# Will this change to a Trainium2 kernel pass its check?

The kernel runs 3 model parts in a row (gemma1b, dsv2, olmo1) on the 8 cores of one Trainium2 chip. It is written with Tile and Bass and kept as a source tree under src/, which a build step joins into one file. The check builds it, runs it in the instruction-level simulator with the race detector on, and compares the outputs with a reference. The source before the change passes.

## The change

~~~diff
--- a/src/common/norms.py
+++ b/src/common/norms.py
@@ -15,17 +15,25 @@
 def squares(k, src, ready, sq):
     k.act.wait(ready)
     return activate(k, sq, src, ACT.Square)
-def token_scale(k, sq, ready, scale, dim, bank, ones=None, on_pool=False):
+def token_scale(k, sq, ready, scale, dim, bank, ones=None):
     pieces = [sq[:, i, :] for i in range(sq.shape[1])]
     sums, t = column_sums(k, bank, pieces, ones or k.sb["ones"][:], [ready, k.m["ones"]])
-    if on_pool:
-        return scale_on_pool(k, scale, sums, t, dim, bank)
     k.act.wait(t, k.m["eps"])
     c = k.banks.free[bank] = rsqrt(k, scale, scale, sums, 1.0 / dim, k.sb["eps"][:])
     return c
-def scale_on_pool(k, scale, sums, ready, dim, bank):
-    k.dve.wait(ready)
-    a = k.banks.free[bank] = ts(k.dve, scale, sums, 1.0 / dim, ALU.mult, 1e-6, ALU.add)
+def pooled_start(k, sq, ready, total, dim, bank):
+    n = sq.shape[-1]
+    out = k.banks.acc(bank, n, 1)
+    k.pe.wait(ready, k.m["ones"], k.banks.free[bank])
+    for i in range(sq.shape[1]):
+        t = mm(k, out, sq[:, i, :], k.sb["ones"][:, 0:1], i == 0, i == sq.shape[1] - 1, mark=i == sq.shape[1] - 1)
+    k.dve.wait(t)
+    a = k.banks.free[bank] = ts(k.dve, total, out, 1.0 / dim, ALU.mult, 1e-6, ALU.add)
     k.pool.wait(a, k.m["eps"])
-    return tt(k.pool, scale, scale, k.sb["minus_half"][:].to_broadcast(list(scale.shape)), ALU.pow)
+    return tt(k.pool, total, total, k.sb["minus_half"][0:n, :], ALU.pow)
+def pooled_end(k, total, ready, bank):
+    n = total.shape[0]
+    out = k.banks.acc(bank, 128, n)
+    k.pe.wait(ready, k.m["ident_f"], k.banks.free[bank])
+    return out, mm(k, out, total.to_broadcast([n, 128]), k.sb["ident_f"][0:n, 0:n], True, True, mark=True)
 
--- a/src/gemma1b/inputs.py
+++ b/src/gemma1b/inputs.py
@@ -15,6 +15,8 @@
         batch = Batch(k, k.act, f"x{i}")
         batch.load(k.sb["x_tok"][:, i, :], x[:, i, :])
         k.m.setdefault("x", []).append(batch.mark())
+def load_last_x(k):
+    k.m["x"].append(k.stream.load(k.sb["x_tok"][:, 2, :], k.ins["gemma1b_x"][256:384, :]))
 def _by_row(k, name):
     return k.sb[name][:], k.ins[f"gemma1b_{name}"].rearrange("(p k) c -> p k c", k=KT)
 def load_keys(k):
@@ -23,8 +25,11 @@
     k.m["w_k"] = batch.mark()
 def load_qkv(k, name, after=()):
     k.m[name] = k.stream.load(*_by_row(k, name), after)
-def load_tables(k, after):
-    k.m["cos"] = [k.stream.load(k.sb[name][:], k.ins[f"gemma1b_{name}"].rearrange("(i p) d -> p i d", p=128), after) for name in ("cos", "sin")]
+def load_tables(k):
+    batch = Batch(k, k.act, "cos")
+    for name in ("cos", "sin"):
+        batch.load(k.sb[name][:], k.ins[f"gemma1b_{name}"].rearrange("(i p) d -> p i d", p=128))
+    k.m["cos"] = batch.mark()
 def load_x48(k):
     x, x48 = k.ins["gemma1b_x"], k.sb["x48"]
     k.m["x48"] = [k.stream.load(x48[16 * g : 16 * g + 16, :], x[bass.ds(k.sp_pid * 16 + 128 * g, 16), :]) for g in range(GROUPS)]
--- a/src/gemma1b/out.py
+++ b/src/gemma1b/out.py
@@ -1,5 +1,5 @@
 from src.common.kit import ALU, F32
-from src.common.norms import over_tiles, over_tokens, squares, token_scale
+from src.common.norms import over_tiles, over_tokens, pooled_end, pooled_start, squares, token_scale
 from src.common.ops import act_copy, copy, mm, tt
 from src.gemma1b.attend import ROWS
 from src.gemma1b.config import D, EACH, KT, OWN
@@ -44,43 +44,64 @@
     c = token_scale(k, sq, k.m["norm sq", g], scale, D, bank)
     k.dve.wait(k.m["norm gained", g], c)
     return tt(k.dve, yg, yg, over_tiles(scale, KT), ALU.mult)
-def first_norm(k, a, y_bank, bank):
-    sb, first, count, on_pool = k.sb, 2 * a, 2 - a, a == 1
+def _natural(x, count):
+    return x.rearrange("p k (g t r) -> p g k t r", g=count, r=2)
+def _gain_first(k, a, y_bank):
+    sb, first, count = k.sb, 2 * a, 2 - a
     cols = slice(EACH * first, EACH * (first + count))
     y = k.banks.acc(y_bank, 128, 2 * KT * 8 * count).rearrange("p (r k g t) -> p g k t r", r=2, k=KT, g=count)
-    natural = lambda x: x[:, :, cols].rearrange("p k (g t r) -> p g k t r", g=count, r=2)
-    if a == 0:
-        sb.tiny("n_scale", [128, OWN], F32)
-    sq = [squares(k, y[:, i], k.m["y_attn", a], natural(sb["nsq"])[:, i]) for i in range(count)]
+    sq = [squares(k, y[:, i], k.m["y_attn", a], _natural(sb["nsq"][:, :, cols], count)[:, i]) for i in range(count)]
     gain = k.g["g_a2"].unsqueeze(2).unsqueeze(3).to_broadcast([128, KT, EACH // 2, 2])
     k.dve.wait(sq, k.m["gains"])
     for i in range(count):
-        k.m["norm gained", first + i] = k.banks.free[y_bank] = tt(k.dve, natural(sb["yg"])[:, i], y[:, i], gain, ALU.mult)
-    c = token_scale(k, sb["nsq"][:, :, cols], sq, sb["n_scale"][:, cols], D, bank, on_pool=on_pool)
-    for i in range(count):
-        k.m["scale1", first + i] = c
-def second_start(k, g):
+        out = _natural(sb["yg"][:, :, cols], count)[:, i]
+        k.m["norm gained", first + i] = k.banks.free[y_bank] = tt(k.dve, out, y[:, i], gain, ALU.mult)
+    return sq, cols
+def first_norm(k, y_bank, bank):
+    sq, cols = _gain_first(k, 0, y_bank)
+    scale = k.sb.tiny("n_scale", [128, OWN], F32)[:, cols]
+    k.m["scale1"] = token_scale(k, k.sb["nsq"][:, :, cols], sq, scale, D, bank)
+def second_start(k, g, scale=None, ready=None):
     sb, t, (_, yg) = k.sb, own(g), norm_room(k, g)
-    k.dve.wait(k.m["norm gained", g], k.m["scale1", g])
-    a = tt(k.dve, yg, yg, over_tiles(sb["n_scale"][:, t], KT), ALU.mult)
+    k.dve.wait(k.m["norm gained", g], ready or k.m["scale1"])
+    a = tt(k.dve, yg, yg, over_tiles(sb["n_scale"][:, t] if scale is None else scale, KT), ALU.mult)
     k.dve.wait(a, k.m["xo"])
-    a = k.m["x1", g] = tt(k.dve, sb["x1"][:, :, t], yg, sb["xo"][:, :, t], ALU.add)
-    k.dve.wait(a)
+    b = k.m["x1", g] = tt(k.dve, sb["x1"][:, :, t], yg, sb["xo"][:, :, t], ALU.add)
+    k.dve.wait(b)
     k.m["x1 gained", g] = tt(k.dve, yg, sb["x1"][:, :, t], over_tokens(k.g["g_m"], EACH), ALU.mult)
+    return a
 def second_squares(k, g):
     k.m["x1 sq", g] = squares(k, k.sb["x1"][:, :, own(g)], k.m["x1", g], norm_room(k, g)[0])
+def _send(k, g, scale, ready):
+    k.dve.wait(k.m["x1 gained", g], ready)
+    a = tt(k.dve, k.sb[f"h_src{g}"][:], norm_room(k, g)[1], over_tiles(scale, KT), ALU.mult)
+    k.m["hT", g] = k.exchange.gather(k.sb[f"hT{g}"][:], k.sb[f"h_src{g}"][:], "R p k t -> S p R k t", after=[a])
+    return a
 def second_end(k, g, bank):
-    sb, (sq, yg), scale = k.sb, norm_room(k, g), k.sb["n_scale"][:, own(g)]
-    c = token_scale(k, sq, k.m["x1 sq", g], scale, D, bank, on_pool=g == 2)
-    k.dve.wait(k.m["x1 gained", g], c)
-    a = tt(k.dve, sb[f"h_src{g}"][:], yg, over_tiles(scale, KT), ALU.mult)
-    k.m["hT", g] = k.exchange.gather(sb[f"hT{g}"][:], sb[f"h_src{g}"][:], "R p k t -> S p R k t", after=[a])
+    scale = k.sb["n_scale"][:, own(g)]
+    _send(k, g, scale, token_scale(k, norm_room(k, g)[0], k.m["x1 sq", g], scale, D, bank))
 def residual(k, y_bank, banks):
-    first_norm(k, 0, y_bank, banks[0])
+    first_norm(k, y_bank, banks[0])
     second_start(k, 0)
     second_squares(k, 0)
     second_start(k, 1)
     second_end(k, 0, banks[1])
     second_squares(k, 1)
     second_end(k, 1, banks[2])
+def late_residual(k, step, y_bank, bank):
+    sb = k.sb
+    if step == 0:
+        total = sb.tiny("n_total", [EACH, 1], F32)[:]
+        over_heads(k, 1, y_bank)
+        sq, cols = _gain_first(k, 1, y_bank)
+        k.m["late scale"] = pooled_start(k, sb["nsq"][:, :, cols], sq, total, D, bank)
+    elif step == 1:
+        scale, t = pooled_end(k, sb["n_total"][:], k.m["late scale"], bank)
+        k.banks.free[bank] = second_start(k, 2, scale, t)
+        second_squares(k, 2)
+    elif step == 2:
+        k.m["late scale"] = pooled_start(k, norm_room(k, 2)[0], k.m["x1 sq", 2], sb["n_total"][:], D, bank)
+    else:
+        scale, t = pooled_end(k, sb["n_total"][:], k.m["late scale"], bank)
+        k.banks.free[bank] = _send(k, 2, scale, t)
 
--- a/src/phases/attention.py
+++ b/src/phases/attention.py
@@ -1,6 +1,5 @@
 from src.common import act_tables, consts
 from src.common.warm import warm
-from src.dsv2 import fold
 from src.dsv2 import inputs as d_inputs
 from src.gemma1b import attend, inputs, out, qkv, tables, turn_x
 def first_loads(k):
@@ -11,16 +10,19 @@
     inputs.load_x(k, 1)
     inputs.load_head_gains(k)
     inputs.load_keys(k)
-    inputs.load_x(k, 2)
+    inputs.load_tables(k)
     act_tables.use(k, "exp")
     consts.fill(k)
     inputs.load_own(k)
     inputs.pad(k)
     consts.load_gains(k)
+    consts.load_rotation(k)
+    d_inputs.load_small(k)
+    consts.load_tables(k)
     k.exchange.prime()
-    inputs.load_tables(k, k.m["x"][0])
-    inputs.load_qkv(k, "w_q")
+    inputs.load_qkv(k, "w_q", k.m["x"][1])
     inputs.load_qkv(k, "w_v")
+    inputs.load_last_x(k)
     inputs.load_out(k)
     for k0 in (0, 3, 6):
         inputs.load_up(k, "w_gate", 0, k0, k0 + 3)
@@ -68,21 +70,19 @@
     qkv.project(k, "k", 2)
     attend.turn_probs(k, 0, 5)
     attend.mix(k, 0, 7)
+    out.partial(k, 0, ((0, 0, 3, False), (2, 3, 3, True), (3, 6, 3, False)))
+def second_queries(k):
     turn_x.token_scales(k, 2, 3)
     qkv.rotate(k, "k", 2, 1)
-    out.partial(k, 0, ((0, 0, 3, False), (2, 3, 3, True), (3, 6, 3, False)))
-def second_queries(k):
     turn_x.own_ew(k, 1, 7)
     tables.build_queries(k, 1, 1)
     qkv.project(k, "q", 1)
+    consts.turn_gains(k, 5)
     qkv.turn_rotated(k, "k", 2, 1)
     qkv.rotate(k, "q", 1, 0)
     qkv.project(k, "v", 2)
     qkv.values(k, 2)
     turn_x.own_x(k, 0)
-    consts.load_rotation(k)
-    d_inputs.load_small(k)
-    consts.turn_gains(k, 5)
     qkv.turn_rotated(k, "q", 1, 0)
 def gemma1b_attention(k):
     first_loads(k)
@@ -91,8 +91,6 @@
     for part, name, after in ((1, "w_gate", k.m["w parts", 0].ready), (1, "w_up", ())):
         inputs.load_up(k, name, part, 0, 9, after)
     second_queries(k)
-    consts.load_tables(k)
-    fold.turn_tables(k, 7)
     out.over_heads(k, 0, 0)
     out.residual(k, 0, (6, 7, 1))
     attend.scores(k, 1, 3)
--- a/src/phases/mlp.py
+++ b/src/phases/mlp.py
@@ -17,10 +17,11 @@
     return {
         0: [lambda: attend.turn_probs(k, 1, 4), lambda: attend.mix(k, 1, 5)],
         1: [lambda: out.partial(k, 1, ((6, 0, 5, False), (7, 5, 4, True)))],
-        5: [lambda: out.over_heads(k, 1, 4), lambda: out.first_norm(k, 1, 4, 5)],
-        6: [lambda: out.second_start(k, 2), lambda: out.second_squares(k, 2)],
-        7: [lambda: out.second_end(k, 2, 6)],
-        8: [lambda: d_inputs.pad(k, [k.m["x1", 2], k.m["y_attn", 1]]), lambda: d_inputs.zero_down(k)],
+        3: [lambda: fold.turn_tables(k, 7)],
+        9: [lambda: out.late_residual(k, 0, 4, 5)],
+        10: [lambda: out.late_residual(k, 1, 4, 5)],
+        11: [lambda: out.late_residual(k, 2, 4, 5)],
+        13: [lambda: out.late_residual(k, 3, 4, 5)],
     }.get(n, [])
 def gemma1b_mlp(k):
     up = lambda g, j: mlp.up_tile(k, g, j, UP[j % 2])
@@ -32,10 +33,12 @@
         for i in {7: (0,), 8: (1, 2), 9: (3, 4), 10: (5,), 11: (6,), 12: (7,), 13: (8,)}.get(n, ()):
             fold.fold_tile(k, "wkv", i)
     act_tables.use(k, "exp")
+    d_inputs.pad(k, [k.m["x1", 2], k.m["y_attn", 1]])
     for n, bank in enumerate((4, 5, 6, 7, 4, 5)):
         mlp.down_part(k, n // 3, n % 3, bank, n % 3 == 1)
         if n > 2:
             fold.fold_tile(k, "wq", n - 3)
+    d_inputs.zero_down(k)
     fold.fold_lift(k)
     late(0)
     finish.start(k, 0, 7)
~~~

## Review

The diff moves loads of tables, x tile 2 and rotation, replaces the Pool norm with pooled_start and pooled_end, and moves fold.turn_tables, pad and zero_down. Which files does src hold?

~~~text
$ wc -l src/*
    1 src/NAME
  206 src/build.py
    3 src/common/act_tables.py
   37 src/common/arena.py
   10 src/common/banks.py
   85 src/common/consts.py
   28 src/common/exchange.py
   16 src/common/finished.py
   34 src/common/kit.py
   29 src/common/lanes.py
   30 src/common/norms.py
   28 src/common/ops.py
   23 src/common/softmax.py
   16 src/common/stream.py
    7 src/common/warm.py
   32 src/dsv2/attend.py
    9 src/dsv2/config.py
   42 src/dsv2/fold.py
   33 src/dsv2/inputs.py
   37 src/dsv2/lift.py
   66 src/dsv2/mlp.py
   51 src/dsv2/out.py
   29 src/dsv2/plan.py
   53 src/dsv2/project.py
   11 src/dsv2/rows.py
   40 src/gemma1b/attend.py
   10 src/gemma1b/config.py
   39 src/gemma1b/finish.py
   60 src/gemma1b/inputs.py
   61 src/gemma1b/mlp.py
   85 src/gemma1b/out.py
   28 src/gemma1b/plan.py
   59 src/gemma1b/qkv.py
   20 src/gemma1b/tables.py
   67 src/gemma1b/turn_x.py
   31 src/main.py
   57 src/olmo1/attend.py
    3 src/olmo1/config.py
   14 src/olmo1/inputs.py
   14 src/olmo1/keys.py
   19 src/olmo1/out.py
   16 src/olmo1/plan.py
   47 src/olmo1/project.py
  100 src/phases/attention.py
   83 src/phases/dsv2.py
    4 src/phases/keys.py
   88 src/phases/last.py
   61 src/phases/mlp.py
   13 src/schedule.py
 1935 total
~~~

What does consts.py load and on which queue or engine, and where does turn_gains wait?

~~~text
$ cat -n src/common/consts.py | sed -n '1,80p'
1	import ml_dtypes
2	import numpy as np
3	from src.common.kit import ALU, BF, F32
4	from src.common.lanes import Mark
5	from src.common.ops import copy, ts, turn
6	NEVER = -(2.0**100)
7	GAINS = [("g_a2", "gemma1b_g_a2", 9), ("g_m", "gemma1b_g_m", 9), ("g_m2", "gemma1b_g_m2", 9), ("d_a", "dsv2_g_a", 16), ("d_c", "dsv2_g_c", 4), ("d_m", "dsv2_g_m", 2), ("o_a", "olmo1_g_a", 16)]
8	def half_swap(width):
9	    m = np.zeros((128, 128), np.float32)
10	    for c in range(128):
11	        base, at = c // width * width, c % width
12	        if at < width // 2:
13	            m[base + at + width // 2, c] = -1.0
14	        else:
15	            m[base + at - width // 2, c] = 1.0
16	    return m
17	def tables():
18	    t = np.arange(128)
19	    return {"swap64": half_swap(64), "twice": np.tile(np.eye(64), (2, 2)),
20	            "swap_twice": np.tile(half_swap(64)[:64, :64], (2, 2)), "swap128": half_swap(128),
21	            "tri": np.where(t[:, None] >= t[None, :], 0.0, NEVER)}
22	def inline(k, name, array):
23	    return k.nc.inline_tensor(array.astype(ml_dtypes.bfloat16), name=f"c_{name}")
24	class Batch:
25	    def __init__(self, k, lane, name):
26	        self.lane, self.sem, self.count = lane, k.tc.alloc_semaphore(name), 0
27	    def load(self, out, in_):
28	        self.lane.eng.dma_start(out=out, in_=in_).then_inc(self.sem, 16)
29	        self.count += 16
30	    def mark(self):
31	        return Mark(self.sem, self.count)
32	def load_ident(k):
33	    ident = k.sb.tiny("ident", [128, 128], BF)
34	    batch = Batch(k, k.act, "ident")
35	    batch.load(ident[:], inline(k, "ident", np.eye(128))[:, :])
36	    k.c["ident"], k.m["ident"] = ident[:], batch.mark()
37	def load_gain(k):
38	    batch = Batch(k, k.act, "g_a raw")
39	    batch.load(k.sb.tiny("g_a raw", [128, 9], BF)[:], k.ins["gemma1b_g_a"].rearrange("(p k) -> p k", k=9))
40	    k.m["g_a raw"] = batch.mark()
41	def load_tables(k):
42	    parts = tables()
43	    table, batch = k.sb.tiny("tables", [128, len(parts), 128], BF), Batch(k, k.pool, "tables")
44	    batch.load(table[:], inline(k, "tables", np.concatenate(list(parts.values()), axis=1)).rearrange("p (n c) -> p n c", c=128))
45	    k.c.update({name: table[:, i, :] for i, name in enumerate(parts)})
46	    k.m["tables"] = batch.mark()
47	def fill(k):
48	    nc, sb = k.nc, k.sb
49	    for name, value in (("ones", 1.0), ("twos", 2.0), ("over512", 2.0**-9), ("over2048", 2.0**-11)):
50	        k.m[name] = k.pool.done(nc.gpsimd.memset(sb.tiny(name, [128, 128], BF)[:], value))
51	    nc.gpsimd.memset(sb.tiny("minus_half", [128, 1], F32)[:], -0.5)
52	    k.m["eps"] = k.pool.done(nc.gpsimd.memset(sb.tiny("eps", [128, 1], F32)[:], 1e-6))
53	def first_gain(k):
54	    k.g["g_a"] = k.sb.tiny("g_a", [128, 9], F32)[:]
55	    k.dve.wait(k.m["g_a raw"])
56	    k.m["g_a"] = ts(k.dve, k.g["g_a"], k.sb["g_a raw"][:], 1.0, ALU.add)
57	    k.dve.wait(k.m["ident"])
58	    k.m["ident_f"] = copy(k.dve, k.sb.tiny("ident_f", [128, 128], F32)[:], k.c["ident"])
59	def load_gains(k):
60	    batch, at = Batch(k, k.pool, "consts2"), 0
61	    raw = k.sb.tiny("gains_raw", [sum(n for _, _, n in GAINS) + 2, 128], BF)
62	    for _, name, n in GAINS:
63	        batch.load(raw[at : at + n, :], k.ins[name].rearrange("(k p) -> k p", p=128))
64	        at += n
65	    k.gains_batch = batch, at
66	def load_rotation(k):
67	    batch, at = k.gains_batch
68	    raw = k.sb["gains_raw"]
69	    for i, name in enumerate(("olmo1_cos", "olmo1_sin")):
70	        for half in (0, 64):
71	            batch.load(raw[at + i : at + i + 1, half : half + 64], k.ins[name][:, :])
72	    k.m["consts2"] = batch.mark()
73	def turn_gains(k, bank):
74	    raw, at = k.sb["gains_raw"], 0
75	    rows = raw.shape[0]
76	    k.pe.wait(k.m["ident"], k.m["consts2"], k.banks.free[bank])
77	    t = turn(k, k.banks.turn(bank, 128, rows), raw[:], k.c["ident"][0:rows, 0:rows], mark=True)
78	    g, src = k.sb.tiny("gains", [128, rows], F32), k.banks.turn(bank, 128, rows)
79	    k.dve.wait(t)
80	    ts(k.dve, g[:, 0:27], src[:, 0:27], 1.0, ALU.add)
~~~

Lines read show Batch (consts.py 24 to 31) owning one semaphore. What count does stream.load reach in stream.py, and does one semaphore serve several loads?

~~~text
$ cat -n src/common/stream.py | sed -n '1,16p'
1	from src.common.lanes import Mark
2	def tiles(dram, k0, k1, p=128):
3	    return dram[p * k0 : p * k1, :].rearrange("(k p) c -> p k c", p=p)
4	class Stream:
5	    def __init__(self, k, depth=16):
6	        self.k, self.depth, self.count = k, depth, 0
7	        self.ring = [k.tc.alloc_semaphore(f"stream{i}") for i in range(depth)]
8	    def load(self, out, in_, after=()):
9	        sp = self.k.sp
10	        sp.wait(after)
11	        turn, slot = divmod(self.count, self.depth)
12	        self.count += 1
13	        if turn:
14	            sp.wait(Mark(self.ring[slot], 16 * turn))
15	        sp.eng.dma_start(out=out, in_=in_).then_inc(self.ring[slot], 16)
16	        return Mark(self.ring[slot], 16 * (turn + 1))
~~~

The diff moves load calls of attention.py and drops the x tile 2 load from the Activation queue. What is the order of the calls within the phases of attention.py?

~~~text
$ cat -n src/phases/attention.py | sed -n '1,80p'
1	from src.common import act_tables, consts
2	from src.common.warm import warm
3	from src.dsv2 import fold
4	from src.dsv2 import inputs as d_inputs
5	from src.gemma1b import attend, inputs, out, qkv, tables, turn_x
6	def first_loads(k):
7	    k.read_core_index()
8	    consts.load_ident(k)
9	    inputs.load_x(k, 0)
10	    consts.load_gain(k)
11	    inputs.load_x(k, 1)
12	    inputs.load_head_gains(k)
13	    inputs.load_keys(k)
14	    inputs.load_x(k, 2)
15	    act_tables.use(k, "exp")
16	    consts.fill(k)
17	    inputs.load_own(k)
18	    inputs.pad(k)
19	    consts.load_gains(k)
20	    k.exchange.prime()
21	    inputs.load_tables(k, k.m["x"][0])
22	    inputs.load_qkv(k, "w_q")
23	    inputs.load_qkv(k, "w_v")
24	    inputs.load_out(k)
25	    for k0 in (0, 3, 6):
26	        inputs.load_up(k, "w_gate", 0, k0, k0 + 3)
27	    inputs.load_x48(k)
28	    for k0 in (0, 3, 6):
29	        inputs.load_up(k, "w_up", 0, k0, k0 + 3)
30	def turn_and_project_keys(k):
31	    warm(k, 8, 5)
32	    consts.first_gain(k)
33	    turn_x.pick(k)
34	    turn_x.token_squares(k, 0)
35	    for kt in range(3):
36	        turn_x.turn_tile(k, kt)
37	    for kt in range(3, 9):
38	        turn_x.turn_tile(k, kt)
39	        qkv.keys(k, kt - 3)
40	        if kt == 4:
41	            tables.spread_gains(k, 1)
42	            turn_x.token_squares(k, 1)
43	        if kt > 4:
44	            tables.build_keys(k, 1, kt - 5)
45	    for kt in range(6, 9):
46	        qkv.keys(k, kt)
47	def first_queries(k):
48	    turn_x.token_scales(k, 0, 2)
49	    qkv.rotate(k, "k", 0, 0)
50	    qkv.project(k, "q", 0)
51	    turn_x.own_ew(k, 0, 7)
52	    qkv.rotate(k, "k", 1, 1)
53	    qkv.turn_rotated(k, "k", 0, 0)
54	    tables.build_queries(k, 1, 0)
55	    qkv.turn_rotated(k, "k", 1, 1)
56	    qkv.rotate(k, "q", 0, 0)
57	    turn_x.token_squares(k, 2)
58	    qkv.project(k, "v", 0)
59	    qkv.values(k, 0)
60	    qkv.project(k, "v", 1)
61	    turn_x.turn_rest(k, 0, 6)
62	    turn_x.turn_rest(k, 1, 4)
63	    qkv.turn_rotated(k, "q", 0, 0)
64	    qkv.values(k, 1)
65	    attend.scores(k, 0, 2)
66	    turn_x.turn_rest(k, 2, 6)
67	    attend.softmax(k, 0, 2)
68	    qkv.project(k, "k", 2)
69	    attend.turn_probs(k, 0, 5)
70	    attend.mix(k, 0, 7)
71	    turn_x.token_scales(k, 2, 3)
72	    qkv.rotate(k, "k", 2, 1)
73	    out.partial(k, 0, ((0, 0, 3, False), (2, 3, 3, True), (3, 6, 3, False)))
74	def second_queries(k):
75	    turn_x.own_ew(k, 1, 7)
76	    tables.build_queries(k, 1, 1)
77	    qkv.project(k, "q", 1)
78	    qkv.turn_rotated(k, "k", 2, 1)
79	    qkv.rotate(k, "q", 1, 0)
80	    qkv.project(k, "v", 2)
~~~

In mlp.py of phases the diff moves the late steps 5, 6 and 7 to 9, 10, 11 and 13, and takes step 8 (pad and zero_down) out of the table. Which banks do up_tile and the down parts use at each step number?

~~~text
$ cat -n src/phases/mlp.py | sed -n '1,61p'
1	from src.common import act_tables
2	from src.dsv2 import fold
3	from src.dsv2 import inputs as d_inputs
4	from src.gemma1b import attend, finish, inputs, mlp, out
5	UP = ((0, 2), (1, 3))
6	def stream_for_dsv2(k):
7	    d_inputs.load_kv(k, [k.m["hT", 1].ready, k.m["kr", "q", 1], k.m["xo"]])
8	    inputs.load_down(k, 0, 3)
9	    inputs.load_down(k, 3, 7)
10	    d_inputs.load_tiles(k, "w_q", 0, 16)
11	    d_inputs.load_tiles(k, "w_lift", 0, 4)
12	    d_inputs.load_tiles(k, "w_o", 0, 16)
13	def gemma1b_down(k, g, banks=(0, 1, 2)):
14	    for c in range(3):
15	        mlp.down_part(k, g, c, banks[c], c == 1)
16	def last_queries(k, n):
17	    return {
18	        0: [lambda: attend.turn_probs(k, 1, 4), lambda: attend.mix(k, 1, 5)],
19	        1: [lambda: out.partial(k, 1, ((6, 0, 5, False), (7, 5, 4, True)))],
20	        5: [lambda: out.over_heads(k, 1, 4), lambda: out.first_norm(k, 1, 4, 5)],
21	        6: [lambda: out.second_start(k, 2), lambda: out.second_squares(k, 2)],
22	        7: [lambda: out.second_end(k, 2, 6)],
23	        8: [lambda: d_inputs.pad(k, [k.m["x1", 2], k.m["y_attn", 1]]), lambda: d_inputs.zero_down(k)],
24	    }.get(n, [])
25	def gemma1b_mlp(k):
26	    up = lambda g, j: mlp.up_tile(k, g, j, UP[j % 2])
27	    late = lambda j: mlp.late_tile(k, 2, j, UP[j % 2])
28	    for n, (g, j) in enumerate([(g, j) for js in (range(4), range(4, 7)) for g in (0, 1) for j in js]):
29	        up(g, j)
30	        for step in last_queries(k, n):
31	            step()
32	        for i in {7: (0,), 8: (1, 2), 9: (3, 4), 10: (5,), 11: (6,), 12: (7,), 13: (8,)}.get(n, ()):
33	            fold.fold_tile(k, "wkv", i)
34	    act_tables.use(k, "exp")
35	    for n, bank in enumerate((4, 5, 6, 7, 4, 5)):
36	        mlp.down_part(k, n // 3, n % 3, bank, n % 3 == 1)
37	        if n > 2:
38	            fold.fold_tile(k, "wq", n - 3)
39	    fold.fold_lift(k)
40	    late(0)
41	    finish.start(k, 0, 7)
42	    fold.fold_tile(k, "wq", 3)
43	    late(1)
44	    finish.end(k, 0, 4)
45	    fold.fold_tile(k, "wq", 4)
46	    late(2)
47	    finish.send(k, 0, 5)
48	    fold.fold_tile(k, "wq", 5)
49	    late(3)
50	    finish.start(k, 1, 6)
51	    fold.fold_tile(k, "wq", 6)
52	    late(4)
53	    finish.end(k, 1, 7)
54	    fold.fold_tile(k, "wq", 7)
55	    fold.fold_tile(k, "wq", 8)
56	    late(5)
57	    finish.send(k, 1, 4)
58	    late(6)
59	    act_tables.use(k, "gelu")
60	    mlp.late_act(k, 2)
61	    act_tables.use(k, "exp")
~~~

The hazards are early load_small, table and rotation bytes; x tile 2 on SP; pad and zero_down after fold_tile; bank 4, 5, 7 reuse; n_total reuse. Lines 16 to 24 of mlp.py put pad and zero_down at step 8, and the change puts pad behind fold_tile wkv. Which banks, tiles and marks does fold.py use in turn_tables, fold_tile and fold_lift?

~~~text
$ cat -n src/dsv2/fold.py | sed -n '1,42p'
1	from src.common.kit import ACT, ALU, BF
2	from src.common.ops import activate, copy, stt, ts, turn
3	def _pairs(out, src, temp):
4	    if out.shape[1] == 192:
5	        return [(out, src, temp)]
6	    by_head = lambda a: a.rearrange("p (h c) -> p h c", h=2)
7	    return [(by_head(out[:, 0:256]), by_head(src)[:, :, 0:128], by_head(temp)[:, :, 0:128]),
8	            (by_head(out[:, 256:384]), by_head(src)[:, :, 128:192], by_head(temp)[:, :, 128:192])]
9	def fold_tile(k, what, j):
10	    sb, dve, g = k.sb, k.dve, k.g["d_a"]
11	    dest, raw, n = sb[f"d_{what}"], sb[f"d_{what}_raw"], {"wkv": 192, "wq": 384}[what]
12	    temp = sb["fold"][:, 0:n]
13	    dve.wait(k.m.get(f"d_{what}_raw"), k.m.get(("loaded", f"d_{what}_raw")), k.m["gains"], k.m.get("folded"))
14	    if j < 7:
15	        a = ts(dve, temp, raw[:, j + 9, :], g[:, j + 9 : j + 10], ALU.mult)
16	        dve.wait(a)
17	    for out, src, t in _pairs(dest[:, j, :], raw[:, j, :], temp):
18	        if j < 7:
19	            a = stt(dve, out, src, g[:, j : j + 1], t, ALU.mult, ALU.add)
20	        else:
21	            a = ts(dve, out, src, g[:, j : j + 1], ALU.mult)
22	    k.m["folded"] = k.m[f"d_{what}"] = a
23	def fold_lift(k):
24	    k.act.wait(k.m["loaded", "d_lift"], k.m["gains"])
25	    for j in range(4):
26	        k.m["d_lift"] = activate(k, k.sb["d_lift"][:, j, :], k.sb["d_lift"][:, j, :], ACT.Copy, scale=k.g["d_c"][:, j : j + 1])
27	def turn_tables(k, bank):
28	    wide = k.sb["fold"][:].bitcast(BF)[:, 0:512].rearrange("p (a b c d) -> p a b c d", a=2, b=2, c=4)
29	    k.pool.wait(k.m["dsv2_small"])
30	    for at, name in enumerate(("cos", "sin")):
31	        for i in (0, 1):
32	            a = copy(k.pool, wide[:, at, i], k.sb[f"d_{name}"][:, i, :].unsqueeze(1).to_broadcast([128, 4, 32]))
33	    k.pe.wait(a, k.banks.free[bank])
34	    for at in (0, 1):
35	        for i in (0, 1):
36	            src = wide[:, at, i].rearrange("p a b -> p (a b)")
37	            t = turn(k, k.banks.turn(bank, 128, 128, 256 * at + 128 * i), src, k.c["ident"], mark=i == 1)
38	    k.act.wait(t)
39	    from_psum = lambda name, at: k.act.done(k.nc.scalar.copy(k.sb[name][:], k.banks.turn(bank, 128, 256, at)))
40	    from_psum("d_cosT", 0)
41	    k.m["d_tables"] = k.banks.free[bank] = from_psum("d_sinT", 256)
42	    k.m["folded"] = t
~~~

At which offsets of which zones does gemma1b/plan.py lay x_tok, nsq, yg, xo, x1, cos, sin and the weights?

~~~text
$ cat -n src/gemma1b/plan.py | sed -n '1,28p'
1	from src.common.kit import BF, F32
2	from src.gemma1b.config import EACH, FF, GROUPS, KT, OWN, PAD
3	BLOCK = 8704
4	def place(k):
5	    row = k.sb.row
6	    row("A", 0, ("x_tok", [128, 3, 1152], BF), ("xT", [128, 9, 384], BF), ("w_k", [128, 9, 256], BF), ("w_v", [128, 9, 256], BF),
7	        ("w_q", [128, 9, 256], BF), ("w_o", [128, 2, 1152], BF),
8	        *((f"w_{way}{a}", [128, 8, 9, 16 - 8 * a], BF) for way in ("src", "dst") for a in (0, 1)))
9	    row("B", 0, ("w_gate", [128, KT * FF + PAD], BF), ("w_up", [128, KT * FF + PAD], BF), ("w_down", [128, 7, 1152], BF))
10	    row("C", 22656, ("junk", [128, 3, 1152], BF), ("x48", [48, 1152], BF))
11	    at = row("D", 0, ("mask", [128, 2, 384], BF), ("cos", [128, 3, 128], BF), ("sin", [128, 3, 128], BF), ("head_gains", [1, 512], BF),
12	             ("ck", [128, 3, 256], F32), ("sk", [128, 3, 256], F32), ("cq", [128, 2, 256], F32), ("sq", [128, 2, 256], F32),
13	             ("kT", [128, 2, 384], BF), ("qT", [128, 2, 192], BF), ("v", [128, 3, 256], BF), ("t1", [128, 2, 256], F32),
14	             ("t2", [128, 2, 256], F32), ("kr", [128, 2, 256], BF), ("prob", [128, 2, 384], F32), ("probn", [128, 2, 384], BF),
15	             ("probT", [128, 3, 192], BF))
16	    at = row("D", at, ("mixT", [128, 2, 192], BF), ("cos_q", [128, 2, 128], BF), ("sin_q", [128, 2, 128], BF))
17	    assert at <= 32768
18	    at = row("D", 32768, ("xo", [128, KT, OWN], BF), ("x1", [128, KT, OWN], F32), ("nsq", [128, KT, OWN], BF), ("yg", [128, KT, OWN], F32))
19	    for g in range(GROUPS):
20	        at = row("D", at, (f"h_src{g}", [128, KT, EACH], BF), (f"yr_src{g}", [128, KT + 2, EACH], BF))
21	    at = row("D", at, ("y0_tok", [16, 1152], BF))
22	    assert at <= 43712
23	    for g in range(GROUPS):
24	        row("D", BLOCK * g + 4096, (f"y_src{g}", [128, 8, KT, EACH], BF), (f"y_dst{g}", [128, 8, KT, EACH], BF))
25	    row("D", BLOCK * 2, ("hT2", [128, 8, KT, EACH], BF), ("hid2", [128, 7, 128], BF), ("gate2", [128, 7, 128], BF))
26	    at = row("D", 43712, *((f"hT{g}", [128, 8, KT, EACH], BF) for g in (0, 1)), *((f"hid{g}", [128, 7, 128], BF) for g in (0, 1)),
27	             ("act1", [128, 2, 128], BF))
28	    assert at <= 58304
~~~

dsv2 tiles may lie over those of the gemma1b plan. At which offsets does dsv2/plan.py lay the tiles of pad, zero_down and the fold?

~~~text
$ cat -n src/dsv2/plan.py | sed -n '1,29p'
1	from src.common.kit import BF, F32
2	from src.dsv2.config import FF, GROUPS, PAD
3	def place(k):
4	    row = k.sb.row
5	    row("C", 0, ("d_wq", [128, 9, 384], BF), ("d_wkv", [128, 9, 192], BF), ("d_lift", [128, 4, 512], BF), ("d_wo", [128, 16, 256], BF),
6	        ("d_down", [128, 6, 2048], BF))
7	    at = row("C", 24704, ("d_wq_raw", [128, 16, 384], BF), ("d_wkv_raw", [128, 16, 192], BF))
8	    assert at <= k.sb.at["d_down"] + 5 * 4096
9	    row("A", 0, ("d_gate", [128, 16 * FF + PAD], BF), ("d_up", [128, 16 * FF + PAD], BF))
10	    at = row("D", 43712, *((f"yr{h}", [128, 8, 11, 16], BF) for h in (0, 1)),
11	             *((f"kvT{h}", [128, 512], BF) for h in (0, 1)), *((f"kv_src{h}", [128, 64], BF) for h in (0, 1)),
12	             *((f"k_raw{h}", [128, 128], BF) for h in (0, 1)))
13	    at = row("D", at, ("qn", [128, 2, 256], BF), ("q_raw", [128, 256], BF), ("q_rot", [128, 256], BF), ("d_t1", [128, 128], F32),
14	        ("d_t2", [128, 128], F32), ("d_cosT", [128, 256], BF), ("d_sinT", [128, 256], BF), ("d_mix_src", [128, 2, 128], BF),
15	        ("k_rot", [128, 256], BF), ("kn", [128, 2, 256], BF), ("fold", [128, 384], F32))
16	    assert k.sb.at["fold"] == 58304 and at <= 60096
17	    row("D", 60096, ("x2", [128, 2, 256], F32))
18	    row("D", 0, ("lat_sq0", [128, 4, 128], BF), ("lat_r0", [128, 128], F32), ("d_prob0", [128, 2, 128], F32), ("d_probn0", [128, 2, 128], BF),
19	        ("d_probT0", [128, 2, 128], BF), ("d_v", [128, 2, 256], BF), ("d_mix0", [128, 8, 2, 128], BF))
20	    row("D", 8704, ("lat_sq1", [128, 4, 128], BF), ("lat_r1", [128, 128], F32), ("d_probn1", [128, 2, 256], BF), ("d_probT1", [128, 2, 256], BF))
21	    row("D", 13312, ("d_mix1", [128, 8, 2, 128], BF))
22	    row("D", 17408, ("xg1", [128, 8, 258], BF), ("d_prob1", [128, 2, 256], F32))
23	    row("D", 27136, ("xg0", [128, 8, 258], BF), ("xg_src", [128, 2, 258], BF))
24	    row("D", 12288, ("x2_sq", [128, 2, 256], BF))
25	    row("D", 0, ("r2", [128, 256], F32), ("d_a", [128, 6, 128], BF))
26	    row("D", 3584, ("y1_tok", [128, 2, 256], BF), *((f"d_hid{g}", [128, 6, n], BF) for g, (_, n) in enumerate(GROUPS)), ("y1b", [128, 2, 256], BF))
27	    row("D", 8704, *((f"d_y_src{g}", [128, 8, 2, n], BF) for g, (_, n) in enumerate(GROUPS)))
28	    for g, place_ in enumerate((58560, 43712, 32768)):
29	        row("D", place_, (f"d_y_dst{g}", [128, 8, 2, GROUPS[g][1]], BF))
~~~

x tile 2 is now loaded by Stream, whose mark is a ring slot (stream.py line 16). Which engines in turn_x.py wait on x and read x_tok, and does each reader of tile 2 wait for its mark?

~~~text
$ cat -n src/gemma1b/turn_x.py | sed -n '1,67p'
1	import concourse.bass as bass
2	from src.common.kit import ACT, ALU, F32
3	from src.common.norms import over_tokens
4	from src.common.ops import activate, copy, mm, rsqrt, ts, tt, turn
5	from src.gemma1b.config import EPS, KT, OWN
6	SHARE = (0, 2, 3, 5, 6, 8)
7	TURN = (0, 7, 6)
8	def turn_tile(k, kt):
9	    b = TURN[kt % 3]
10	    k.pe.wait(k.m["ident"], k.banks.free[b])
11	    for i in range(2):
12	        k.pe.wait(k.m["x"][i])
13	        t = turn(k, k.banks.turn(b, 128, 128, 128 * i), k.sb["x_tok"][:, i, bass.ds(kt, 128, step=KT)], k.c["ident"], mark=i == 1)
14	    out, src, gain = k.sb["xT"][:, kt, 0:256], k.banks.turn(b, 128, 256), k.g["g_a"][:, kt : kt + 1]
15	    lane = k.dve if kt in SHARE else k.act
16	    lane.wait(t, k.m["g_a"])
17	    e = ts(k.dve, out, src, gain, ALU.mult) if kt in SHARE else activate(k, out, src, ACT.Copy, scale=gain)
18	    k.banks.free[b] = e
19	    k.m.setdefault("xT", []).append(e)
20	def turn_rest(k, n, bank):
21	    tiles_ = range(4 * n, min(4 * n + 4, KT))
22	    k.pe.wait(k.m["x"][2], k.banks.free[bank])
23	    for kt in tiles_:
24	        t = turn(k, k.banks.turn(bank, 128, 128, 128 * (kt - 4 * n)), k.sb["x_tok"][:, 2, bass.ds(kt, 128, step=KT)], k.c["ident"], mark=kt == tiles_[-1])
25	    k.dve.wait(t)
26	    src = k.banks.turn(bank, 128, 128 * len(tiles_)).rearrange("p (k t) -> p k t", k=len(tiles_))
27	    e = tt(k.dve, k.sb["xT"][:, 4 * n : tiles_[-1] + 1, 256:384], src, over_tokens(k.g["g_a"][:, 4 * n : tiles_[-1] + 1], 128), ALU.mult)
28	    k.banks.free[bank] = e
29	    k.m.setdefault("xT rest", []).append(e)
30	def pick(k):
31	    k.m["pick"] = copy(k.dve, k.sb.tiny("pick", [128, 64], F32)[:], k.c["ident"][:, bass.ds(k.dve_pid % 2, 64, step=2)])
32	def token_squares(k, i):
33	    sb = k.sb
34	    if i == 0:
35	        sb.tiny("x_ssq", [128, 3], F32)
36	    k.act.wait(k.m["x"][i])
37	    k.m["x_ssq", i] = activate(k, sb["junk"][:, i, :], sb["x_tok"][:, i, :], ACT.Square, accum=sb["x_ssq"][:, i : i + 1])
38	def token_scales(k, i0, i1):
39	    sb, c = k.sb, slice(i0, i1)
40	    if i0 == 0:
41	        for n in ("x_w", "x_r", "x_ew"):
42	            sb.tiny(n, [128, 3], F32)
43	    ssq, w, r, ew = (sb[n][:, c] for n in ("x_ssq", "x_w", "x_r", "x_ew"))
44	    k.dve.wait([k.m["x_ssq", i] for i in range(i0, i1)])
45	    a = ts(k.dve, w, ssq, 1.0 / 1152, ALU.mult, EPS, ALU.add)
46	    k.dve.wait(a)
47	    b = ts(k.dve, ew, w, EPS, ALU.mult)
48	    k.act.wait(a, k.m["eps"])
49	    e = rsqrt(k, r, r, ssq, 1.0 / 1152, sb["eps"][:])
50	    for i in range(i0, i1):
51	        k.m["ew", i], k.m["r", i] = b, e
52	def own_ew(k, i, bank):
53	    sb, n = k.sb, 64 * (2 - i)
54	    if i == 0:
55	        sb.tiny("q_ew", [128, 2], F32)
56	    out = k.banks.acc(bank, n, 1)
57	    for part, j in enumerate((0, 1) if i == 0 else (2,)):
58	        k.pe.wait(k.m["ew", j], k.m["pick"], k.banks.free[bank])
59	        t = mm(k, out[64 * part : 64 * part + 64, :], sb["pick"][:], sb["x_ew"][:, j : j + 1], True, True, mark=True)
60	    k.dve.wait(t)
61	    k.m["q ew", i] = k.banks.free[bank] = copy(k.dve, sb["q_ew"][0:n, i : i + 1], out)
62	def own_x(k, bank):
63	    k.pe.wait(k.m["x48"], k.banks.free[bank])
64	    for kt in range(KT):
65	        t = turn(k, k.banks.turn(bank, 128, OWN, OWN * kt), k.sb["x48"][:, 128 * kt : 128 * kt + 128], k.c["ident"][0:48, 0:48], mark=kt == KT - 1)
66	    k.dve.wait(t)
67	    k.m["xo"] = k.banks.free[bank] = copy(k.dve, k.sb["xo"][:], k.banks.turn(bank, 128, 432).rearrange("p (k t) -> p k t", k=KT))
~~~

Marks of the moved loads and tiles need their reader lists. Which lines of src use cos, x, norm gained, scale1, x1, y_attn, n_scale or ident_f?

~~~text
$ grep -rnE 'm\["(cos|x|consts2|tables|small|scale1|gains|ident_f|norm gained|y_attn|x1)"|n_scale|scale_on_pool|first_norm|second_start|minus_half|gains_batch|ident_f' src
src/olmo1/project.py:7:    dve.wait(k.m["tables"], k.m["gains"])
src/olmo1/project.py:29:def token_scales(k, bank):
src/olmo1/attend.py:14:    k.pe.wait(a, k.m["ident_f"], k.banks.free[bank])
src/olmo1/attend.py:15:    k.m["o_s"] = turn(k, k.banks.acc(bank, PAIRS, 128), sb["o_s"][:], sb["ident_f"][:], mark=True)
src/olmo1/attend.py:45:    t = mm(k, w, sb["o_w_new"][:].to_broadcast([PAIRS, 128]), sb["ident_f"][0:PAIRS, 0:PAIRS], True, True, mark=True)
src/gemma1b/inputs.py:27:    k.m["cos"] = [k.stream.load(k.sb[name][:], k.ins[f"gemma1b_{name}"].rearrange("(i p) d -> p i d", p=128), after) for name in ("cos", "sin")]
src/gemma1b/tables.py:16:    k.dve.wait(k.m["head gains"], k.m["cos"])
src/gemma1b/turn_x.py:12:        k.pe.wait(k.m["x"][i])
src/gemma1b/turn_x.py:22:    k.pe.wait(k.m["x"][2], k.banks.free[bank])
src/gemma1b/turn_x.py:36:    k.act.wait(k.m["x"][i])
src/gemma1b/turn_x.py:38:def token_scales(k, i0, i1):
src/gemma1b/finish.py:2:from src.common.norms import squares, token_scale
src/gemma1b/finish.py:25:    a = token_scale(k, norm_room(k, g)[0], ready, scale, 2048, bank, ones)
src/gemma1b/out.py:2:from src.common.norms import over_tiles, over_tokens, squares, token_scale
src/gemma1b/out.py:31:    k.m["y_attn", a] = t
src/gemma1b/out.py:39:    k.dve.wait(a, k.m["gains"])
src/gemma1b/out.py:40:    k.m["norm gained", g] = tt(k.dve, yg, y, over_tokens(gain, EACH), ALU.mult)
src/gemma1b/out.py:41:    return k.m["norm gained", g]
src/gemma1b/out.py:43:    (sq, yg), scale = norm_room(k, g), k.sb["n_scale"][:, own(g)]
src/gemma1b/out.py:44:    c = token_scale(k, sq, k.m["norm sq", g], scale, D, bank)
src/gemma1b/out.py:45:    k.dve.wait(k.m["norm gained", g], c)
src/gemma1b/out.py:47:def first_norm(k, a, y_bank, bank):
src/gemma1b/out.py:53:        sb.tiny("n_scale", [128, OWN], F32)
src/gemma1b/out.py:54:    sq = [squares(k, y[:, i], k.m["y_attn", a], natural(sb["nsq"])[:, i]) for i in range(count)]
src/gemma1b/out.py:56:    k.dve.wait(sq, k.m["gains"])
src/gemma1b/out.py:58:        k.m["norm gained", first + i] = k.banks.free[y_bank] = tt(k.dve, natural(sb["yg"])[:, i], y[:, i], gain, ALU.mult)
src/gemma1b/out.py:59:    c = token_scale(k, sb["nsq"][:, :, cols], sq, sb["n_scale"][:, cols], D, bank, on_pool=on_pool)
src/gemma1b/out.py:61:        k.m["scale1", first + i] = c
src/gemma1b/out.py:62:def second_start(k, g):
src/gemma1b/out.py:64:    k.dve.wait(k.m["norm gained", g], k.m["scale1", g])
src/gemma1b/out.py:65:    a = tt(k.dve, yg, yg, over_tiles(sb["n_scale"][:, t], KT), ALU.mult)
src/gemma1b/out.py:67:    a = k.m["x1", g] = tt(k.dve, sb["x1"][:, :, t], yg, sb["xo"][:, :, t], ALU.add)
src/gemma1b/out.py:71:    k.m["x1 sq", g] = squares(k, k.sb["x1"][:, :, own(g)], k.m["x1", g], norm_room(k, g)[0])
src/gemma1b/out.py:73:    sb, (sq, yg), scale = k.sb, norm_room(k, g), k.sb["n_scale"][:, own(g)]
src/gemma1b/out.py:74:    c = token_scale(k, sq, k.m["x1 sq", g], scale, D, bank, on_pool=g == 2)
src/gemma1b/out.py:79:    first_norm(k, 0, y_bank, banks[0])
src/gemma1b/out.py:80:    second_start(k, 0)
src/gemma1b/out.py:82:    second_start(k, 1)
src/phases/last.py:54:    project.token_scales(k, 4)
src/phases/mlp.py:20:        5: [lambda: out.over_heads(k, 1, 4), lambda: out.first_norm(k, 1, 4, 5)],
(65 lines in all)
~~~

Line 36 of turn_x.py waits Act on x and line 22 waits PE on x tile 2. The change puts out.partial with banks 0, 2 and 3 between qkv.project of k tile 2 and its rotate. Which bank holds that projection, and when is its free mark set?

~~~text
$ cat -n src/gemma1b/qkv.py | sed -n '1,59p'
1	import concourse.bass as bass
2	from src.common.kit import ACT, ALU, F32
3	from src.common.ops import activate, copy, mm, rsqrt, stt, tt, turn
4	from src.gemma1b.config import KT
5	BANK = {("k", 0): 2, ("k", 1): 3, ("k", 2): 4, ("q", 0): 5, ("q", 1): 6, ("v", 0): 7, ("v", 1): 0, ("v", 2): 1}
6	def _mm(k, what, i, kt):
7	    w, n = k.sb[f"w_{what}"][:, kt, :], _rows(what, i)
8	    if what == "q":
9	        x = k.sb["xT"][:, kt, bass.ds(k.pe_parity + 256 * i, n, step=2)]
10	    else:
11	        x = k.sb["xT"][:, kt, 128 * i : 128 * i + 128]
12	    return mm(k, k.banks.acc(BANK[what, i], n, 256), x, w, kt == 0, kt == KT - 1, mark=kt == KT - 1)
13	def keys(k, kt):
14	    k.pe.wait(k.m["xT"][kt], k.m["w_k"], [k.banks.free[BANK["k", i]] for i in range(2)])
15	    for i in range(2):
16	        k.m["proj", "k", i] = _mm(k, "k", i, kt)
17	def project(k, what, i):
18	    late = i == 2 or (what, i) == ("q", 1)
19	    k.pe.wait(k.m["xT rest" if late else "xT"], k.m[f"w_{what}"], k.banks.free[BANK[what, i]])
20	    for kt in range(KT):
21	        k.m["proj", what, i] = _mm(k, what, i, kt)
22	def values(k, i):
23	    bank = BANK["v", i]
24	    k.act.wait(k.m["proj", "v", i], k.m["r", i])
25	    e = activate(k, k.sb["v"][:, i, :], k.banks.acc(bank, 128, 256), ACT.Copy, scale=k.sb["x_r"][:, i : i + 1])
26	    k.banks.free[bank] = e
27	    k.m.setdefault("v", []).append(e)
28	def _rows(what, i):
29	    return 64 if (what, i) == ("q", 1) else 128
30	def rotate(k, what, i, slot):
31	    sb, dve, pool, n = k.sb, k.dve, k.pool, _rows(what, i)
32	    if "h_ssq" not in sb.tensors:
33	        sb.tiny("h_ssq", [128, 5], F32), sb.tiny("h_rr", [128, 5], F32)
34	    src, at = k.banks.acc(BANK[what, i], n, 256), i + 3 * (what == "q")
35	    ssq, rr = sb["h_ssq"][0:n, at : at + 1], sb["h_rr"][0:n, at : at + 1]
36	    k.act.wait(k.m["proj", what, i], k.m.get("junk"))
37	    a = k.m["junk"] = activate(k, sb["junk"][0:n, 0, 0:256], src, ACT.Square, accum=ssq)
38	    ew, ew_ready = (sb["x_ew"], k.m["ew", i]) if what == "k" else (sb["q_ew"], k.m["q ew", i])
39	    k.act.wait(a, ew_ready)
40	    a = rsqrt(k, rr, rr, ssq, 1.0 / 256, ew[0:n, i : i + 1])
41	    dve.wait(a, k.m["table", what] if what == "k" else k.m["table", what, i], k.m.get(("t free", slot)))
42	    c, s = "c" + what, "s" + what
43	    t1, t2, kr = sb["t1"][0:n, slot, :], sb["t2"][0:n, slot, :], sb["kr"][0:n, slot, :]
44	    stt(dve, t1, src, rr, sb[c][0:n, i, :], ALU.mult, ALU.mult)
45	    a = stt(dve, t2, src, rr, sb[s][0:n, i, :], ALU.mult, ALU.mult)
46	    k.banks.free[BANK[what, i]] = a
47	    pool.wait(a, k.m.get(("kr free", slot)))
48	    tt(pool, kr[:, 0:128], t1[:, 0:128], t2[:, 128:256], ALU.subtract)
49	    k.m["t free", slot] = k.m["kr", what, i] = tt(pool, kr[:, 128:256], t1[:, 128:256], t2[:, 0:128], ALU.add)
50	def turn_rotated(k, what, i, slot):
51	    sb, n, bank = k.sb, _rows(what, i), BANK[what, i]
52	    k.pe.wait(k.m["kr", what, i], k.banks.free[bank])
53	    for half in (0, 1):
54	        t = turn(k, k.banks.turn(bank, 128, n, n * half), sb["kr"][0:n, slot, 128 * half : 128 * half + 128], k.c["ident"][0:n, 0:n], mark=half == 1)
55	    k.m["kr free", slot] = t
56	    k.dve.wait(t)
57	    e = copy(k.dve, sb[f"{what}T"][:, :, 128 * i : 128 * i + n], k.banks.turn(bank, 128, 2 * n).rearrange("p (h t) -> p h t", h=2))
58	    k.banks.free[bank] = e
59	    k.m.setdefault(f"{what}T", []).append(e)
~~~

qkv.py line 5 puts k tile 2 in bank 4, and the moved partial uses 0, 2 and 3, so that bank is safe. The row of d_gate and d_up starts at A offset 0 in dsv2/plan.py line 9. Inside src/dsv2, which lines wait on d_pad, d_down, d_tables, folded, d_gate, d_up or the small tables?

~~~text
$ grep -rnE 'd_pad|d_down|d_tables|folded|d_gate|d_up|dsv2_small|"tables"|on_pool|FF =|PAD =|HIDDEN =|EACH|OWN' src/dsv2
src/dsv2/config.py:1:TOKENS, D, FF = 256, 2048, 684
src/dsv2/config.py:5:HIDDEN = [(128 * j, min(128, FF - 128 * j)) for j in range(6)]
src/dsv2/config.py:6:PAD = 128 * 6 - FF
src/dsv2/inputs.py:7:    batch = Batch(k, k.pool, "dsv2_small")
src/dsv2/inputs.py:10:    k.m["dsv2_small"] = batch.mark()
src/dsv2/inputs.py:18:def load_up(k, name, k0, k1, after):
src/dsv2/inputs.py:23:    for name in ("d_gate", "d_up"):
src/dsv2/inputs.py:24:        k.m["d_pad"] = k.pool.done(k.nc.gpsimd.memset(k.sb[name][:, 16 * FF : 16 * FF + PAD], 0.0))
src/dsv2/inputs.py:28:        k.m["d_down zeros"] = k.pool.done(k.nc.gpsimd.memset(k.sb["d_down"][rows, 5, :], 0.0))
src/dsv2/inputs.py:29:def load_down(k, hidden, after):
src/dsv2/inputs.py:33:        k.m.setdefault("d_down", []).append(k.stream.load(k.sb["d_down"][0:rows, j, :], src, [after, k.m["folded"], k.m["d_down zeros"]]))
src/dsv2/mlp.py:6:    k.pe.wait(k.m["d_pad"], k.m[w], k.m["xg", h], k.banks.free[bank])
src/dsv2/mlp.py:21:    for w, bank, out in (("d_gate", banks[0], _a(k, g)), ("d_up", banks[1], sb[f"d_hid{g}"])):
src/dsv2/mlp.py:40:    k.pe.wait(k.m["d_down"], k.m["d_hid", g], k.banks.free[bank])
src/dsv2/mlp.py:44:            t = mm(k, y[:, s, :], sb["d_down"][:, j, 128 * m : 128 * m + 128], sb[f"d_hid{g}"][:, j, :], j == 0, j == 5, mark=j == 5)
src/dsv2/project.py:37:    k.pe.wait(ready, k.m["tables"], k.banks.free[bank])
src/dsv2/project.py:42:    dve.wait(t, k.m["d_tables"], k.m.get("d_t free"))
src/dsv2/plan.py:6:        ("d_down", [128, 6, 2048], BF))
src/dsv2/plan.py:8:    assert at <= k.sb.at["d_down"] + 5 * 4096
src/dsv2/plan.py:9:    row("A", 0, ("d_gate", [128, 16 * FF + PAD], BF), ("d_up", [128, 16 * FF + PAD], BF))
src/dsv2/fold.py:13:    dve.wait(k.m.get(f"d_{what}_raw"), k.m.get(("loaded", f"d_{what}_raw")), k.m["gains"], k.m.get("folded"))
src/dsv2/fold.py:22:    k.m["folded"] = k.m[f"d_{what}"] = a
src/dsv2/fold.py:29:    k.pool.wait(k.m["dsv2_small"])
src/dsv2/fold.py:41:    k.m["d_tables"] = k.banks.free[bank] = from_psum("d_sinT", 256)
src/dsv2/fold.py:42:    k.m["folded"] = t
~~~

tables.py line 16 puts cos behind its mark. The dsv2 lines read show a wait for d_pad on PE (mlp.py line 6), for the zeros at the load that writes d_down (inputs.py line 33), and for d_tables on the DVE (project.py line 42). Does the changed kernel run clean in the check?

## Verdict

1. The change moves loads, turn_tables, pad and zero_down, and replaces the late Pool norm by pooled_start and pooled_end.
2. Loads: cos is awaited at tables.py line 16; x tile 2 at turn_x.py lines 22 and 36; consts2 at consts.py line 76. stream.py lines 13 to 16 guard slot reuse; the mark of each Batch carries the count of its loads.
3. Bank 4 (qkv.py line 5) holds k tile 2 until the later rotate; partial uses 0, 2, 3, turn_probs 5, mix 7. No overlap.
4. Bank 5: pooled_start frees it by the DVE ts; pooled_end by the first tt of second_start or by _send. n_total passes PE, DVE, Pool with a wait at each step; the DVE waits PE before rewriting.
5. The broadcast matmul form stands in olmo1/attend.py line 45.
6. turn_tables: fold lies at D 58304, where gemma1b's row ends at the latest (plan.py line 28). fold_tile waits folded, a PE mark behind the transposes; project.py line 42 waits d_tables.
7. pad keeps x1 2 and y_attn 1; dsv2/mlp.py line 6 waits d_pad; inputs.py line 33 waits the zeros.
8. Waits name marks emitted earlier. Weightiest and open: the longer Pool load queue before prime, and 16-row fp32 operands; both likely harmless. Likely passes.

Forecast: passes.

## The check

~~~text
tile_stack_gemma1b_dsv2_olmo1.py: 47 modules, 1812 lines
Relative error of output 0 in the simulator: 5.175e-03
Relative error of output 1 in the simulator: 6.810e-03
Relative error of output 2 in the simulator: 7.752e-03
1 passed
~~~

## What the pass rests on

The run passed with relative errors of 5.175e-03, 6.810e-03 and 7.752e-03, so the changed kernel ran clean; why it did is not shown. The new norm hands n_total from Pool to PE. Does the check need the wait on ready in pooled_end?

In pooled_end, PE waits on ready, the mark of the Pool pow in pooled_start, before it reads n_total. Of the two marks that remain, ident_f is the DVE copy of consts.py line 58, and the bank's free mark is the DVE ts of pooled_start; both come before the pow and do not cover it. Without ready, PE can read n_total while Pool rewrites it in place, so nothing orders the Pool write against the PE read. The kernel should fail as a data race, named RaceCondition, likely on n_total at the late residual's step 1 matmul.

~~~diff
--- a/src/common/norms.py
+++ b/src/common/norms.py
@@ -34,6 +34,6 @@
 def pooled_end(k, total, ready, bank):
     n = total.shape[0]
     out = k.banks.acc(bank, 128, n)
-    k.pe.wait(ready, k.m["ident_f"], k.banks.free[bank])
+    k.pe.wait(k.m["ident_f"], k.banks.free[bank])
     return out, mm(k, out, total.to_broadcast([n, 128]), k.sb["ident_f"][0:n, 0:n], True, True, mark=True)
 
~~~

The build should succeed and the simulator should end with RaceCondition, a data race between the Pool tensor_tensor pow that writes n_total and the PE matmul of pooled_end in norms.py that reads it.

~~~text
tile_stack_gemma1b_dsv2_olmo1.py: 47 modules, 1812 lines
E   concourse.bass_interp.WorkerRaceCondition: Worker process crashed during simulation: 4 (exit code 1)
E   Worker 4 raised bass_rust.RaceCondition: Single-core race (core 3)
E   READ(timed_kernel/n_total_1169) without proper synchronization with prior op WRITE(timed_kernel/n_total_1169) which is Pool instruction #49, but this READ is only synchronized with Pool instructions through #48.
E   Prior Instruction I-1196 :  PL TensorTensor wait:S[lane_dve]>=90 out=[dt.float32@timed_kernel/n_total_1169_set:[[1, 16], [1, 1]]] in=[dt.float32@timed_kernel/n_total_1169_set:[[1, 16], [1, 1]], dt.float32@timed_kernel/minus_half_263_set:[[1, 16], [1, 1]]] op=AluOpType.pow  update:S[lane_pool]++1 layer=timed_kernel
E   Current Instruction I-1231 :  PE Matmult wait:S[lane_dve]>=90 out=[dt.float32@bank5_set:[[512, 128], [1, 16]]] in=[dt.float32@timed_kernel/ident_f_325_set:[[128, 16], [1, 16]], dt.float32@timed_kernel/n_total_1169_set:[[1, 16], [0, 128]]] start_tensor_calc=True stop_tensor_calc=True tile_size=(32, 128) tile_position=(0, 0)  update:S[lane_pe]++1 layer=timed_kernel
E   Prior WRITE AP: PhysicalAccessPattern(ap=[[1, 16], [1, 1]], offset=0, dtype=dt.float32, dynamic_ap_info=None, memref='timed_kernel/n_total_1169', memsetref='timed_kernel/n_total_1169_set', shape_register=None, bass_ap=None)
E   Current READ AP: PhysicalAccessPattern(ap=[[1, 16], [0, 128]], offset=0, dtype=dt.float32, dynamic_ap_info=None, memref='timed_kernel/n_total_1169', memsetref='timed_kernel/n_total_1169_set', shape_register=None, bass_ap=None)
E   Shadow view of prior WRITE:750
E   Shadow view of current READ:777
E   Prior Instruction Traceback:
E     File "test_sim_stack_gemma1b_dsv2_olmo1.py", line 1161, in test_tile_stack_gemma1b_dsv2_olmo1
E       _rtest()
E     File "test_sim_stack_gemma1b_dsv2_olmo1.py", line 867, in test_tile_stack_gemma1b_dsv2_olmo1
E       _ret = tile_stack_gemma1b_dsv2_olmo1_kernel(tc, ins, outs)
E     File "src/main.py:26, in tile_stack_gemma1b_dsv2_olmo1_kernel
E       schedule__run(k)
E     File "src/schedule.py:5, in schedule__run
E       phases_mlp__gemma1b_mlp(k)
E     File "src/phases/mlp.py:32, in phases_mlp__gemma1b_mlp
E       step()
E     File "src/phases/mlp.py:21, in <lambda>
E     File "src/gemma1b/out.py:97, in gemma1b_out__late_residual
E       k.m["late scale"] = common_norms__pooled_start(k, sb["nsq"][:, :, cols], sq, total, gemma1b_config__D, bank)
E     File "src/common/norms.py:33, in common_norms__pooled_start
E       return common_ops__tt(k.pool, total, total, k.sb["minus_half"][0:n, :], common_kit__ALU.pow)
E     File "src/common/ops.py:14, in common_ops__tt
E       return lane.done(lane.eng.tensor_tensor(out=out, in0=a, in1=b, op=op))
E   Current Instruction Traceback:
E     File "test_sim_stack_gemma1b_dsv2_olmo1.py", line 1161, in test_tile_stack_gemma1b_dsv2_olmo1
E       _rtest()
E     File "test_sim_stack_gemma1b_dsv2_olmo1.py", line 867, in test_tile_stack_gemma1b_dsv2_olmo1
E       _ret = tile_stack_gemma1b_dsv2_olmo1_kernel(tc, ins, outs)
E     File "src/main.py:26, in tile_stack_gemma1b_dsv2_olmo1_kernel
E       schedule__run(k)
E     File "src/schedule.py:5, in schedule__run
E       phases_mlp__gemma1b_mlp(k)
E     File "src/phases/mlp.py:32, in phases_mlp__gemma1b_mlp
E       step()
E     File "src/phases/mlp.py:22, in <lambda>
E     File "src/gemma1b/out.py:99, in gemma1b_out__late_residual
...
E       return out, common_ops__mm(k, out, total.to_broadcast([n, 128]), k.sb["ident_f"][0:n, 0:n], True, True, mark=True)
E     File "src/common/ops.py:3, in common_ops__mm
E       inst = k.nc.tensor.matmul(out, lhsT=lhsT, rhs=rhs, start=start, stop=stop)
E   caused by RuntimeError: in instruction I-1231: OpDebugInfo(OpDebugInfoData { op_name: None, tensorizer_id: None, filename: Some("tile_stack_gemma1b_dsv2_olmo1.py"), lineno: Some(280), bass_funcname: Some("common_ops__mm"), kernel_name: Some("test_tile_stack_gemma1b_dsv2_olmo1:timed_kernel"), 
1 failed
~~~

## Why

In src/common/norms.py, pooled_start has two writes to n_total: the DVE ts fills it, then the Pool pow rewrites it in place. The PE matmul in pooled_end reads it after waiting on ready, the mark of that pow. With ready removed from that wait, the run ended in RaceCondition on n_total: the pow was Pool instruction #49, and the read was synchronized with Pool only through #48. The wait printed on the matmul, lane_dve at 90, was the same one printed on the pow. The runs do not isolate the moved loads, turn_tables, pad, zero_down or the bank choices; the pass covers them together. In pooled_start, where DVE filled n_total and Pool then rewrote it in place, the pooled_end matmul that waited on Pool's mark passed, and the one left with DVE's marks alone raced.

Read before the verdict: src/common/consts.py:1-80, src/common/stream.py:1-16, src/phases/attention.py:1-80, src/phases/mlp.py:1-61, src/dsv2/fold.py:1-42, src/gemma1b/plan.py:1-28, src/dsv2/plan.py:1-29, src/gemma1b/turn_x.py:1-67, src/gemma1b/qkv.py:1-59.
